# Will this change to a Trainium2 kernel pass its check?

The kernel runs 3 model parts in a row (pythia, gemma, granited) on the 8 cores of one Trainium2 chip. It is written with Tile and Bass and kept as a source tree under src/, which a build step joins into one file. The check builds it, runs it in the instruction-level simulator with the race detector on, and compares the outputs with a reference. The source before the change passes.

## The change

~~~diff
--- /dev/null
+++ b/src/gemma/gated.py
@@ -0,0 +1,39 @@
+from src.common.env import ACT, ALU, BF16, P
+from src.gemma import config as c
+from src.gemma import plan
+from src.gemma.mlp import TILES
+BANKS = 2
+def semaphores(env):
+    return {name: env.tc.alloc_semaphore(f"gated_{name}") for name in ("pe", "act", "dve")}
+def run(env, half, s):
+    nc, a, gm = env.nc, env.arena, env.state["gm"]
+    sems = gm.setdefault("gated", None) or semaphores(env)
+    gm["gated"] = sems
+    pe, act, dve = sems["pe"], sems["act"], sems["dve"]
+    names = [f"gemma_w_gate{s}", f"gemma_w_up{s}"]
+    weights = [env.stream.get(name) for name in names]
+    h2, hid = gm["h2"][half], gm["hid", half]
+    toks = h2[:].rearrange("f r k (a p) -> f k a r p", a=2)
+    acc = [env.state["acc"].next("gm_gated", [P, 2, 256]) for _ in range(BANKS)]
+    g = [a.sb("gm_gelu", [P, 256], BF16, plan.GELU_AT[n]) for n in range(BANKS)]
+    read = [h2[:], *(page[0][:] for w in weights for page in w.pages)]
+    done = {(pe, 2 * TILES): read, (act, TILES): [], (dve, TILES): [hid[:], *(t[:] for t in acc + g)]}
+    with env.tc.tile_critical(name=f"gated{half}{s}", done=done):
+        for m in range(TILES):
+            bank, gate = acc[m % BANKS], g[m % BANKS]
+            if m >= BANKS:
+                nc.tensor.wait_ge(dve, m - BANKS + 1)
+            for j, w in enumerate(weights):
+                for k in range(c.KT):
+                    last = nc.tensor.matmul(bank[:, j], lhsT=w.at(k, slice(m * P, m * P + P)), rhs=toks[:, k], start=k == 0, stop=k == c.KT - 1)
+                last.then_inc(pe, 1)
+            if m >= BANKS:
+                nc.scalar.wait_ge(dve, m - BANKS + 1)
+            nc.scalar.wait_ge(pe, 2 * m + 1)
+            nc.scalar.activation(out=gate[:], in_=bank[:, 0], func=ACT.Gelu_apprx_tanh).then_inc(act, 1)
+            nc.vector.wait_ge(act, m + 1)
+            nc.vector.wait_ge(pe, 2 * m + 2)
+            nc.vector.tensor_tensor(out=hid[:, TILES * s + m, :], in0=bank[:, 1], in1=gate[:], op=ALU.mult).then_inc(dve, 1)
+    if half:
+        env.stream.done(*names)
+
--- a/src/gemma/sequence.py
+++ b/src/gemma/sequence.py
@@ -5,7 +5,7 @@
 from src.gemma import config as c
 from src.gemma import mlp as products
 from src.gemma import owner as rows
-from src.gemma import plan, qkv
+from src.gemma import gated, plan, qkv
 from src.granited import attention as gr_attention
 from src.granited import plan as gr_plan
 from src.granited import residual as gr_residual
@@ -62,11 +62,13 @@
     stream.pump(after=st["mark"])
     for p in publish:
         p.store()
-    finish(second, products.gate_up(env, 1, 1))
+    finish(second)
+    gated.run(env, 1, 1)
     st["ex"].close()
     gr_residual.open_entry(env)
     gr_tables.build(env)
-    finish(products.gate_up(env, 0, 2), products.gate_up(env, 1, 2))
+    gated.run(env, 0, 2)
+    gated.run(env, 1, 2)
     stream.give(plan.GELU_AT[0], arena.G)
 def down(env):
     st, stream = env.state, env.stream
~~~

## Review

The change moves three gate and up product blocks into hand-synchronised critical sections in src/gemma/gated.py. This look, from the hunks of src/gemma/sequence.py, asks what order surrounds the replaced calls.

~~~text
$ cat -n src/gemma/sequence.py | sed -n '1,80p'
1	from itertools import chain
2	from src.common import arena, owner, rank0
3	from src.common.order import finish, step, weave
4	from src.gemma import attention as att
5	from src.gemma import config as c
6	from src.gemma import mlp as products
7	from src.gemma import owner as rows
8	from src.gemma import plan, qkv
9	from src.granited import attention as gr_attention
10	from src.granited import plan as gr_plan
11	from src.granited import residual as gr_residual
12	from src.granited import tables as gr_tables
13	from src.pythia import config as py_config
14	def tick(env, at, pages):
15	    return lambda n: env.stream.tick(pages, env.state["mark"]) if n == at else None
16	def attention(env):
17	    st, stream = env.state, env.stream
18	    own = st["own_chain"]
19	    qkv.start(env)
20	    weave(qkv.run(env, 0), (own[1], 3, 1), after=tick(env, 3, 3))
21	    halves = [att.run(env, half) for half in range(2)]
22	    values = qkv.values(env, 0)
23	    step(values)
24	    step(own[1])
25	    step(halves[0])
26	    finish(values, own[1])
27	    step(halves[0])
28	    rows.arrive(env)
29	    st["ex"].close()
30	    st["publish0"] = [rank0.Publish(env, half, py_config.KT, env.outs[0]) for half in range(2)]
31	    rows.open_round(env, "h2", c.D, arena.G2, "b", [p.every for p in st["publish0"]])
32	    qkv.turn_values(env, 0)
33	    finish(halves[0], products.attention_out(env, 0))
34	    middle = st["gm_middle"] = [rows.middle(env, half) for half in range(2)]
35	    step(middle[0])
36	    weave(qkv.run(env, 1), (middle[0], 2, 1), after=tick(env, 2, 3))
37	    values = qkv.values(env, 1)
38	    step(values)
39	    step(middle[0])
40	    step(halves[1])
41	    finish(middle[0], values)
42	    step(halves[1])
43	    stream.give(arena.G, arena.RECV)
44	    qkv.turn_values(env, 1)
45	    finish(halves[1], products.attention_out(env, 1))
46	    rows.arrive(env, block=True)
47	    step(middle[1])
48	def mlp(env):
49	    st, stream = env.state, env.stream
50	    middle, publish = st["gm_middle"], st["publish0"]
51	    stream.give(arena.NT, gr_plan.ENTRY_AT)
52	    gr_tables.fetch(env)
53	    send = chain(*(publish[half].send(lambda: st["ex"], st[f"y0{half}"], owner.ROWS_AT) for half in range(2)))
54	    pages = {0: 3, 3: 6}
55	    weave(products.gate_up(env, 0, 0), (middle[1], 3, 1), after=lambda n: stream.tick(pages.get(n, 0), st["mark"]))
56	    weave(products.gate_up(env, 0, 1), (middle[1], 0, 1), (send, 0, 1))
57	    finish(middle[1], send)
58	    rows.arrive(env)
59	    second = products.gate_up(env, 1, 0)
60	    step(second)
61	    stream.paced = False
62	    stream.pump(after=st["mark"])
63	    for p in publish:
64	        p.store()
65	    finish(second, products.gate_up(env, 1, 1))
66	    st["ex"].close()
67	    gr_residual.open_entry(env)
68	    gr_tables.build(env)
69	    finish(products.gate_up(env, 0, 2), products.gate_up(env, 1, 2))
70	    stream.give(plan.GELU_AT[0], arena.G)
71	def down(env):
72	    st, stream = env.state, env.stream
73	    finish(products.down(env, 0))
74	    leave = st["leave"] = [rows.leave(env, half) for half in range(2)]
75	    def first():
76	        yield from leave[0]
77	        gr_residual.send_entry(env)
78	    first = first()
79	    step(first)
80	    keys = gr_attention.turn_keys(env, 0)
~~~

The printed lines 55 to 70 show the order, with the three replaced blocks finished at lines 65 and 69 and stream.give at 70; what finish does lies in src/common/order.py and stays unread. This look, from the import of TILES in the diff, asks how the old gate_up allocates accumulators, gelu tiles and weights.

~~~text
$ cat -n src/gemma/mlp.py | sed -n '1,75p'
1	from src.common import arena
2	from src.common.env import ACT, ALU, BF16, P
3	from src.common.pages import Load, rows_of
4	from src.gemma import config as c
5	from src.common.products import accumulate
6	from src.common.evac import copy
7	from src.gemma import plan
8	CHUNK = 384
9	TILES = CHUNK // P
10	def o_loads(env):
11	    return [Load("gemma_o", 2, 1, c.D, rows_of(env.ins["gemma_w_o"].rearrange("(k p) n -> p k n", p=P)), run=c.RUN)]
12	def mlp_loads(env):
13	    def cols(name, s, k, n):
14	        src = env.ins[name][:, s * n : (s + 1) * n].rearrange("(k p) n -> p k n", p=P)
15	        return Load(f"{name}{s}", k, k // 3, n, rows_of(src), run=c.RUN if n > CHUNK else 0)
16	    pairs = [cols(name, s, c.KT, CHUNK) for s in range(c.FF // CHUNK) for name in ("gemma_w_gate", "gemma_w_up")]
17	    return pairs + [cols("gemma_w_down", s, c.FF // P, 2 * CHUNK) for s in range(c.D // CHUNK // 2)]
18	def loads(env):
19	    return o_loads(env) + mlp_loads(env)
20	def rows_out(env, half, name, kt, lhs, rhs, done=lambda s: None):
21	    st = env.state
22	    part = st["gm"][f"part{half}"] = env.arena.sb(f"{name}{half}", [P, 2, c.D], BF16, plan.PART_AT[name][half])
23	    for s in range(c.D // CHUNK):
24	        for a in range(2):
25	            toks = slice(P * a, P * a + P)
26	            acc = st["acc"].next(name, [P, CHUNK])
27	            env.state["mark"] = accumulate(env, acc[:], ((lhs(k, toks), rhs(k, s)) for k in range(kt)))
28	            copy(env, a, part[:, a, s * CHUNK : (s + 1) * CHUNK], acc[:])
29	        if half:
30	            done(s)
31	        yield
32	def attention_out(env, half):
33	    mixt, w = env.state["gm"]["mixt"][:, :, 256 * half : 256 * half + 256], env.stream.get("gemma_o")
34	    yield from rows_out(env, half, "gm_part", 2, lambda k, toks: mixt[:, k, toks], lambda k, s: w.at(k, slice(s * CHUNK, (s + 1) * CHUNK)))
35	    if half:
36	        env.stream.done("gemma_o")
37	def gate_up(env, half, s):
38	    st, a = env.state, env.arena
39	    gm = st["gm"]
40	    if s == 0:
41	        gm["hid", half] = a.sb(f"gm_hid{half}", [P, c.FF // P, 256], BF16, plan.HID_AT[half])
42	    toks = gm["h2"][half][:].rearrange("f r k (a p) -> f k a r p", a=2)
43	    names = [f"gemma_w_gate{s}", f"gemma_w_up{s}"]
44	    for m in range(TILES):
45	        acc = st["acc"].next("gm_gu", [P, 2, 256])
46	        for j, name in enumerate(names):
47	            w = env.stream.get(name)
48	            env.state["mark"] = accumulate(env, acc[:, j], ((w.at(k, slice(m * P, m * P + P)), toks[:, k]) for k in range(c.KT)))
49	            if j == 0:
50	                yield
51	        out = gm["hid", half][:, TILES * s + m, :]
52	        gelu(env, out, acc[:, 0], acc[:, 1], m % 2)
53	        yield
54	    if half:
55	        env.stream.done(*names)
56	def gelu(env, out, gate, up, turn):
57	    g = env.arena.sb("gm_gelu", [P, 256], BF16, plan.GELU_AT[turn])
58	    env.nc.scalar.activation(out=g[:], in_=gate, func=ACT.Gelu_apprx_tanh)
59	    env.nc.vector.tensor_tensor(out=out, in0=up, in1=g[:], op=ALU.mult)
60	def down(env, half):
61	    hid, get = env.state["gm"]["hid", half], env.stream.get
62	    def done(s):
63	        if s % 2:
64	            env.stream.done(f"gemma_w_down{s // 2}")
65	    def rhs(k, s):
66	        return get(f"gemma_w_down{s // 2}").at(k, slice((s % 2) * CHUNK, (s % 2 + 1) * CHUNK))
67	    yield from rows_out(env, half, "gm_down", c.FF // P, lambda k, toks: hid[:, k, toks], rhs, done)
~~~

Lines 37 to 59 of src/gemma/mlp.py show one acc.next per m of three, alternating gelu tiles by m % 2, and a mark after each accumulate, which the new file does not set. From st["acc"].next, this look asks where accumulator banks come from.

~~~text
$ cat -n src/common/banks.py | sed -n '1,40p'
1	from src.common.env import F32
2	ALL = dict(acc=[0, 1, 2, 3], tp=[4, 5], att=[6, 7])
3	NARROW = dict(acc=[0, 1], own=[2, 3])
4	def use(env, plan):
5	    env.state.update({name: Banks(env.arena, banks) for name, banks in plan.items()})
6	class Banks:
7	    def __init__(self, arena, banks):
8	        self.arena, self.banks, self.turn = arena, banks, 0
9	    def next(self, name, shape, dtype=F32):
10	        bank = self.banks[self.turn % len(self.banks)]
11	        self.turn += 1
12	        return self.arena.bank(name, bank, shape, dtype)
~~~

Lines 9 to 12 of src/common/banks.py rotate through the listed banks and return the tile that arena.bank makes. From that call and a.sb in the diff, this look asks how tiles are placed.

~~~text
$ cat -n src/common/arena.py | sed -n '1,60p'
1	from src.common.env import BF16, F32
2	BANK = 2048
3	KB = 1024
4	CONSTS = {"common": (0, 4 * KB), "pythia": (4 * KB, 9 * KB), "gemma": (9 * KB, 14 * KB), "granited": (4 * KB, 9 * KB)}
5	ACT0 = 14 * KB
6	X = ACT0
7	NT = X + 24 * KB
8	HA = NT + 20 * KB
9	G = HA + 20 * KB
10	RECV = G + 18 * KB
11	RING = RECV + 10 * KB
12	G2 = 173 * KB
13	RING_END = G2
14	END = G2 + 18 * KB
15	class Arena:
16	    def __init__(self, tc, stack):
17	        self.sbuf = stack.enter_context(tc.sbuf_pool(name="arena", bufs=1))
18	        self.psum = stack.enter_context(tc.psum_pool(name="banks", bufs=1))
19	        self.top = {layer: start for layer, (start, _) in CONSTS.items()}
20	    def sb(self, name, shape, dtype, at):
21	        return self.sbuf.tile(list(shape), dtype, name=name, tag=f"{name}@{at}", offset=at)
22	    def bank(self, name, bank, shape, dtype=F32):
23	        return self.psum.tile(list(shape), dtype, name=name, tag=f"{name}@{bank}", offset=bank * BANK)
24	    def const(self, layer, name, shape, dtype):
25	        at = self.top[layer]
26	        self.top[layer] = at + bytes_of(shape, dtype)
27	        assert self.top[layer] <= CONSTS[layer][1], (name, self.top[layer])
28	        return self.sb(f"{layer}_{name}", shape, dtype, at)
29	def bytes_of(shape, dtype):
30	    size = 2 if dtype == BF16 else 4
31	    for n in shape[1:]:
32	        size *= n
33	    return (size + 31) // 32 * 32
~~~

The bank list is NARROW or ALL depending on the phase, and which one applies is not shown yet. From gated.py's tile_critical and alloc_semaphore, this look asks where else in src they are used and with which done arguments.

~~~text
$ grep -rnE 'tile_critical|alloc_semaphore|banks\.use|use\(env|wait_ge|sem_clear' src
src/pythia/sequence.py:52:    banks.use(env, banks.NARROW)
src/pythia/sequence.py:60:    banks.use(env, banks.ALL)
src/schedule.py:19:        banks.use(env, banks.ALL)
src/common/banks.py:4:def use(env, plan):
src/common/stream.py:11:        self.sems, self.turn = [env.tc.alloc_semaphore(f"page{n}") for n in range(SEMS)], 0
src/common/stream.py:54:            with self.env.tc.tile_critical(name=f"load_{load.name}_{lo}", done={(sem, 16 * len(jobs)): [tile]}) as section:
~~~

Tiles sit at fixed offsets with tags by name and offset, banks hold 2048 bytes each, and the one other critical section is src/common/stream.py:54, whose done maps a pair to a tile list. From the diff's done dictionary, this look asks where the library defines tile_critical.

~~~text
$ grep -rnE 'tile_critical|done_sems|def alloc_semaphore|critical.*done|done.*critical' lib/concourse
(library or docs, not printed)
~~~

The search pointed to lib/concourse/tile_rust.pyi, where line 849 defines tile_critical, with alloc_semaphore at line 734 of the same file. From the diff's done dictionary, this look asks what done promises.

~~~text
$ cat -n lib/concourse/tile_rust.pyi | sed -n '846,925p'
(library or docs, not printed)
~~~

Those lines give only the signature with done as pairs mapped to access patterns, so its promises were not shown. From that signature, this look asks which documentation lines state entry order, what done covers, and the rule for semaphore values across sections.

~~~text
$ grep -rnE 'done=|tile_critical.*(enter|exit|entry|section|done)|alloc_semaphore|semaphores? .*(section|critical|start|zero|clear)' docs
(library or docs, not printed)
~~~

The hits pointed to docs/trainium-docs/programming-models/02-tile.md lines 118 to 180: values count from section entry, so sharing semaphores over sections is supported. From that hit, this look asks what entry waits for under done, and when each listed tile counts as finished.

~~~text
$ cat -n docs/trainium-docs/programming-models/02-tile.md | sed -n '116,182p'
(library or docs, not printed)
~~~

The page answers it: listed tiles finish at their value, Tile adds entry waits per accessed tensor, and left-out written tensors keep drains. From env.stream.get, w.pages and env.stream.done in the diff, this look asks what page[0] is and whether get loads.

~~~text
$ cat -n src/common/stream.py | sed -n '1,80p'
1	from src.common import arena, order
2	from src.common.env import BF16, P
3	from src.common.pages import Weight
4	SEMS = 16
5	SMALL = 4096
6	class Stream:
7	    def __init__(self, env):
8	        self.env = env
9	        self.free = [(arena.RING, arena.RING_END)]
10	        self.queue, self.held = [], {}
11	        self.sems, self.turn = [env.tc.alloc_semaphore(f"page{n}") for n in range(SEMS)], 0
12	        self.paced = False
13	    def add(self, loads):
14	        for load in loads:
15	            self.held[load.name] = Weight(load)
16	            self.queue += [(load, lo) for lo in range(0, load.rows, load.per)]
17	        self.flow()
18	    def give(self, base, end):
19	        self.free.append((base, end))
20	    def room(self, size):
21	        if size > SMALL:
22	            self.free = merged(self.free)
23	        n = next((n for n, (a, b) in enumerate(self.free) if b - a >= size), None)
24	        if n is None:
25	            return None
26	        a, b = self.free[n]
27	        self.free[n : n + 1] = [(a + size, b)] if b - a > size else []
28	        return a
29	    def flow(self):
30	        if not self.paced:
31	            self.pump()
32	    def tick(self, pages, after):
33	        self.pump(pages, after)
34	    def pump(self, pages=None, after=None):
35	        while self.queue and pages != 0:
36	            load, lo = self.queue[0]
37	            hi = min(load.rows, lo + load.per)
38	            shape = [P, hi - lo, load.width]
39	            size = arena.bytes_of(shape, BF16)
40	            at = self.room(size)
41	            if at is None:
42	                return
43	            self.queue.pop(0)
44	            pages = pages and pages - 1
45	            tile = self.env.arena.sb(f"w_{load.name}_{lo}", shape, BF16, at)
46	            self.held[load.name].pages.append((tile, at, size))
47	            jobs = []
48	            for part, src in load.pieces(tile[:], lo, hi):
49	                width = part.shape[-1]
50	                run = load.run or width
51	                jobs += [(part[..., n : min(n + run, width)], src[..., n : min(n + run, width)]) for n in range(0, width, run)]
52	            sem = self.sems[self.turn % SEMS]
53	            self.turn += 1
54	            with self.env.tc.tile_critical(name=f"load_{load.name}_{lo}", done={(sem, 16 * len(jobs)): [tile]}) as section:
55	                if after:
56	                    order.follow(self.env, section, after.ins)
57	                    after = None
58	                for part, src in jobs:
59	                    self.env.nc.sync.dma_start(out=part, in_=src).then_inc(sem, 16)
60	    def get(self, name):
61	        w = self.held[name]
62	        assert len(w.pages) == -(-w.load.rows // w.load.per), (name, len(w.pages), self.queue[:1], self.free)
63	        return w
64	    def done(self, *names):
65	        for name in names:
66	            for _, at, size in self.held.pop(name).pages:
67	                self.give(at, at + size)
68	        self.flow()
69	def merged(free):
70	    out = []
71	    for a, b in sorted(free):
72	        if out and out[-1][1] == a:
73	            a = out.pop()[0]
74	        out.append((a, b))
75	    return out
~~~

Lines 45 to 68 of src/common/stream.py answer it: page[0] is the whole page tile, get looks up the weight and loads nothing, and done returns ranges for new loads in listed sections. From GELU_AT, hid, h2 and matmul in the diff, this look asks about placements, neighbours and matmul arguments.

~~~text
$ grep -rnE '(GELU|HID|ENTRY|PART|H2|ROWS|SENT|TABLE|Y|BACK)[A-Z0-9]*_AT\b.*=|GELU_AT|HID_AT|ENTRY_AT|"h2"|\.matmul\(|def accumulate|def open_round|def open_entry|"mark"\]' src
src/pythia/mlp.py:15:    hid = st["py_hid"] = env.arena.sb("hid", [P, c.FF // P, c.T], BF16, plan.HID_AT)
src/pythia/mlp.py:23:            nc.tensor.matmul(acc[:], lhsT=w.at(k, slice(at, at + P)), rhs=st["py_h_m"][:, k, :], start=k == 0, stop=k == c.KT - 1)
src/pythia/plan.py:7:HID_AT = HA
src/pythia/plan.py:9:PART_AT = [NT, NT + 10240]
src/pythia/attention.py:17:    nc.tensor.matmul(s[:, 0:n], lhsT=st["py_qkt"][:, h, q_cols], rhs=st["py_qkt"][:, c.HEADS + h, 0:n], start=True, stop=False)
src/pythia/attention.py:18:    nc.tensor.matmul(s[:, q_cols], lhsT=env.consts.ident[:], rhs=env.consts.causal[:], start=False, stop=True)
src/pythia/qkv.py:54:                        nc.tensor.matmul(acc[j][ch][:], lhsT=st["py_h_a"][:, k, toks], rhs=weight.at(k, slice(ch * w, (ch + 1) * w)), start=k == 0, stop=k == c.KT - 1)
src/gemma/owner.py:4:def open_round(env, name, width, at, stream, others=()):
src/gemma/owner.py:41:    yield from spread(env, x2[:], "g_m", gm["h2"][half])
src/gemma/mlp.py:27:            env.state["mark"] = accumulate(env, acc[:], ((lhs(k, toks), rhs(k, s)) for k in range(kt)))
src/gemma/mlp.py:41:        gm["hid", half] = a.sb(f"gm_hid{half}", [P, c.FF // P, 256], BF16, plan.HID_AT[half])
src/gemma/mlp.py:42:    toks = gm["h2"][half][:].rearrange("f r k (a p) -> f k a r p", a=2)
src/gemma/mlp.py:48:            env.state["mark"] = accumulate(env, acc[:, j], ((w.at(k, slice(m * P, m * P + P)), toks[:, k]) for k in range(c.KT)))
src/gemma/mlp.py:57:    g = env.arena.sb("gm_gelu", [P, 256], BF16, plan.GELU_AT[turn])
src/gemma/sequence.py:15:    return lambda n: env.stream.tick(pages, env.state["mark"]) if n == at else None
src/gemma/sequence.py:31:    rows.open_round(env, "h2", c.D, arena.G2, "b", [p.every for p in st["publish0"]])
src/gemma/sequence.py:51:    stream.give(arena.NT, gr_plan.ENTRY_AT)
src/gemma/sequence.py:55:    weave(products.gate_up(env, 0, 0), (middle[1], 3, 1), after=lambda n: stream.tick(pages.get(n, 0), st["mark"]))
src/gemma/sequence.py:62:    stream.pump(after=st["mark"])
src/gemma/sequence.py:70:    stream.give(plan.GELU_AT[0], arena.G)
src/gemma/sequence.py:82:    weave(products.down(env, 1), (first, 2, 1), (keys, 0, 1), after=lambda n: stream.tick(4, st["mark"]) if n in (1, 3) else None)
src/gemma/plan.py:9:HID_AT = [HA, HA + 4608]
src/gemma/plan.py:10:GELU_AT = [HA + 17408, HA + 18432]
src/gemma/plan.py:12:PART_AT = {"gm_part": [NT, NT + 10240], "gm_down": [G2, G2 + 9216]}
src/gemma/qkv.py:20:        env.state["mark"] = accumulate(env, acc[:, m], ((w.at(k, slice(m * P, m * P + P)), toks[:, k]) for k in range(c.KT)))
src/common/products.py:1:def accumulate(env, out, terms):
src/common/products.py:4:        last = env.nc.tensor.matmul(out, lhsT=lhs, rhs=rhs, start=n == 0, stop=n == len(terms) - 1)
src/common/owner.py:8:ROWS_AT = arena.X + 13312
src/common/owner.py:9:X_ROWS_AT = [arena.X + 13312, arena.X + 18432]
src/common/owner.py:10:LAST_ROWS_AT = arena.G2 + 7168
src/common/owner.py:18:                env.state["mark"] = env.nc.tensor.matmul(ps[:, j, 16 * a : 16 * a + 16], lhsT=recv[:, a, P * (lo + j) : P * (lo + j + 1)], rhs=env.consts.token[:], start=True, stop=True)
src/granited/sequence.py:11:        for base, end in ((owner.KEEP_AT[0], plan.SMALL_AT), (plan.ENTRY_AT, arena.HA), (arena.RECV, arena.RING), arena.CONSTS["gemma"]):
src/granited/plan.py:2:ENTRY_AT = NT + 16384
src/granited/attention.py:36:        nc.tensor.matmul(sel[:, d // 2, :, d % 2], lhsT=st["sel"][:, d].rearrange("p h s e -> p (h s e)"), rhs=raw[:], start=True, stop=True)
src/granited/attention.py:54:        nc.tensor.matmul(scores[:, b], lhsT=kt[:, b, :], rhs=bd[:, b], start=True, stop=True)
src/granited/attention.py:63:    nc.tensor.matmul(s[:, c.PAST :], lhsT=prod[:].rearrange("e b g -> e (b g)"), rhs=env.consts.ones[0:64, 0:1], start=True, stop=True)
src/granited/attention.py:82:    nc.tensor.matmul(wide[:].rearrange("e b g -> e (b g)"), lhsT=env.consts.ones[:, 0:64], rhs=diag[:], start=True, stop=True)
src/granited/attention.py:87:        nc.tensor.matmul(out[:, b], lhsT=v.at(b), rhs=pt[:, b], start=True, stop=True)
src/granited/residual.py:36:def open_entry(env):
src/granited/residual.py:38:    every = env.state["entry"] = env.arena.sb("gr_entry", [P, CORES, c.KT, 16], BF16, plan.ENTRY_AT)
(43 lines in all)
~~~

The lines give hid at HA and HA + 4608, gelu tiles at HA + 17408 and HA + 18432; h2 gets arena.G2 as its base (sequence.py line 31, parameter at of open_round), where plan.py line 12 also puts gm_down; the body of open_round was not printed. The diff lets ACT read bank[:, 0] at pe 2m + 1 while PE fills bank[:, 1]. Which documentation lines govern a read and a matmul in one PSUM bank?

~~~text
$ grep -rnE '[Ss]ame (2 ?Ki?B )?(PSUM )?bank|one PSUM bank|single PSUM bank|PSUM bank.*(collision|race|concurrent|while|read|fault)|bank.*(at the same time|simultaneous)' docs
(library or docs, not printed)
~~~

The hits answer it: docs/trainium-docs/memories/02-psum.md lines 11 and 187 forbid a PE write and an ACT read of one bank and quadrant at once, and 02-tile.md line 303 says that Tile serializes such a pair when both accesses are within one tensor. The section loses that guard. Does the check report the unordered bank access?

## Verdict

1. The change puts three gate/up blocks into sections with hand-written waits; Tile adds no waits between the instructions of a body (02-tile.md line 118).
2. Banks: acc is [P, 2, 256] F32, 2048 bytes, one bank (arena.py lines 2 and 23). Gate and up are its halves. The old gelu was traced after both products (mlp.py lines 47 to 52), and outside a section Tile orders a matmul write and an ACT read in one bank of one tensor (02-tile.md line 303), so ACT waited for the up matmuls.
3. Now ACT waits for pe >= 2m + 1, the gate product alone. PE goes straight on to write bank[:, 1] while ACT reads bank[:, 0], in all partitions. Nothing orders the two: this is a PSUM bank collision (02-psum.md lines 11 and 187). It fires already at m = 0; a wait for 2m + 2 would cover both products.
4. Reuse at m = 2: PE and ACT wait for dve >= 1, and DVE had waited for ACT; closed.
5. Counts: the body adds 6, 3 and 3, the listed values, with one engine per semaphore; later sections count from entry (02-tile.md lines 147 and 157); closed.
6. Pages are listed whole at pe 6 (stream.py lines 45, 46 and 54); hid, acc and g are listed at dve 3; closed. Gelu offsets are 1024 apart for 512 bytes; closed between them.
7. h2 has its base at arena.G2, where gm_down is placed later (sequence.py line 31, plan.py line 12); the order of that reuse was not traced, but h2 is listed at pe 6, so weighed as small. That the race detector reports step 3 is likely; it weighs most.

Forecast: data race.

## The check

~~~text
tile_stack_pythia_gemma_granited.py: 43 modules, 1668 lines
E   concourse.bass_interp.WorkerRaceCondition: Worker process crashed during simulation: 1 (exit code 1), 2 (exit code 1), 3 (exit code 1), 4 (exit code 1), 5 (exit code 1), 6 (exit code 1), 7 (exit code 1), 8 (exit code 1)
E   Worker 1 raised bass_rust.PsumBankConflict: PSUM bank conflict (core 0): Activation READ(gm_gated_4129) and the earlier PE WRITE(gm_gated_4129) both use PSUM bank 3, partitions 0-31, and nothing orders them: the earlier instruction is PE instruction #3697 and engine Activation is only synchronized with PE instructions through #3694. Two engines may not access one 2048-byte PSUM bank within the same 32-partition quadrant at the same time, reads included and whether or not their bytes overlap (here partitions 0-127 on PE and 0-127 on Activation): the bank is one single-ported RAM per partition and the hardware does not arbitrate. On trn2 the NEFF runs to completion and NRT reports TRAINIUM_NC_ERROR_TYPE_PSUM_COLLISION (NRT_EXEC_COMPLETED_WITH_ERR, code 1004), a colliding read can return corrupted data and a colliding Activation or DVE write is mostly dropped; measured for every pairing of a PE write, an Activation read or write and a DVE read or write in one block, clean across quadrants and across banks. Order the two with a semaphore wait, or put them on different banks. (neuron-
E   Prior Instruction I-4155 :  PE Matmult out=[dt.float32@gm_gated_4129_set+256:[[512, 128], [1, 256]]] in=[dt.bfloat16@h21_2085_set+64:[[4608, 128], [16, 2], [576, 8], [1, 16]], dt.bfloat16@w_gemma_w_up1_0_2733_set+768:[[2304, 128], [1, 128]]] start_tensor_calc=False stop_tensor_calc=False tile_size=(128, 128) tile_position=(0, 0)  layer=timed_kernel
E   Current Instruction I-4172 : ACT Activation wait:S[DVE_88]>=385 out=[dt.bfloat16@gm_gelu_4131_set:[[256, 128], [1, 256]]] in=[dt.float32@gm_gated_4129_set:[[512, 128], [1, 256]], 0, 1, 0] func=ActivationFunctionType.Gelu_apprx_tanh  update:S[gated_act]++1 layer=timed_kernel
E   Prior WRITE AP: PhysicalAccessPattern(ap=[[512, 128], [1, 256]], offset=256, dtype=dt.float32, dynamic_ap_info=None, memref='gm_gated_4129', memsetref='gm_gated_4129_set', shape_register=None, bass_ap=None)
E   Current READ AP: PhysicalAccessPattern(ap=[[512, 128], [1, 256]], offset=0, dtype=dt.float32, dynamic_ap_info=None, memref='gm_gated_4129', memsetref='gm_gated_4129_set', shape_register=None, bass_ap=None)
E   Prior Instruction Traceback:
E     File "test_sim_stack_pythia_gemma_granited.py", line 1161, in test_tile_stack_pythia_gemma_granited
E       _rtest()
E     File "test_sim_stack_pythia_gemma_granited.py", line 867, in test_tile_stack_pythia_gemma_granited
E       _ret = tile_stack_pythia_gemma_granited_kernel(tc, ins, outs)
E     File "src/main.py:8, in tile_stack_pythia_gemma_granited_kernel
E       schedule__run(tc, ins, outs)
E     File "src/schedule.py:27, in schedule__run
E       gemma_sequence__mlp(env)
E     File "src/gemma/sequence.py:66, in gemma_sequence__mlp
E       gemma_gated__run(env, 1, 1)
E     File "src/gemma/gated.py:28, in gemma_gated__run
E       last = nc.tensor.matmul(bank[:, j], lhsT=w.at(k, slice(m * common_env__P, m * common_env__P + common_env__P)), rhs=toks[:, k], start=k == 0, stop=k == gemma_config__KT - 1)
E   Current Instruction Traceback:
E     File "test_sim_stack_pythia_gemma_granited.py", line 1161, in test_tile_stack_pythia_gemma_granited
E       _rtest()
E     File "test_sim_stack_pythia_gemma_granited.py", line 867, in test_tile_stack_pythia_gemma_granited
E       _ret = tile_stack_pythia_gemma_granited_kernel(tc, ins, outs)
E     File "src/main.py:8, in tile_stack_pythia_gemma_granited_kernel
E       schedule__run(tc, ins, outs)
E     File "src/schedule.py:27, in schedule__run
E       gemma_sequence__mlp(env)
E     File "src/gemma/sequence.py:66, in gemma_sequence__mlp
E       gemma_gated__run(env, 1, 1)
E     File "src/gemma/gated.py:33, in gemma_gated__run
E       nc.scalar.activation(out=gate[:], in_=bank[:, 0], func=common_env__ACT.Gelu_apprx_tanh).then_inc(act, 1)
E   (The other workers' errors are in this exception's `raised`, and on stderr.)
1 failed
~~~

## Finding the cause

The result answers the question: the simulator names a PSUM bank conflict on bank 3 between the ACT read at src/gemma/gated.py line 33 and the PE write at line 28. Does raising the ACT wait to both products of the tile order the two?

The message PsumBankConflict names ACT reading gm_gated_4129 at offset 0 (src/gemma/gated.py line 33) and PE writing the same tensor at offset 256 (line 28), both in bank 3. The tile [P, 2, 256] in F32 fills the 2048 bytes of one bank. PE increments pe once after the gate product and once after the up product. ACT waits for pe >= 2 * m + 1, the gate product alone, so the matmuls into bank[:, 1] run while ACT reads bank[:, 0]. A bank is single-ported, so disjoint bytes do not help. The old code had the order from Tile, which serializes a matmul write and an ACT read of one bank within a tensor. The added line nc.scalar.wait_ge(pe, 2 * m + 1) waits for the gate product alone; the value 2 * m + 2 covers both products.

~~~diff
--- a/src/gemma/gated.py
+++ b/src/gemma/gated.py
@@ -29,7 +29,7 @@
                 last.then_inc(pe, 1)
             if m >= BANKS:
                 nc.scalar.wait_ge(dve, m - BANKS + 1)
-            nc.scalar.wait_ge(pe, 2 * m + 1)
+            nc.scalar.wait_ge(pe, 2 * m + 2)
             nc.scalar.activation(out=gate[:], in_=bank[:, 0], func=ACT.Gelu_apprx_tanh).then_inc(act, 1)
             nc.vector.wait_ge(act, m + 1)
             nc.vector.wait_ge(pe, 2 * m + 2)
~~~

The check likely passes. ACT then reads a bank after both products, DVE reads it after ACT, and PE returns to it after dve >= m - 1, so each bank has one user at a time. The other bank keeps PE busy meanwhile. The unread placement of h2 is the remaining risk.

~~~text
tile_stack_pythia_gemma_granited.py: 43 modules, 1668 lines
Relative error of output 0 in the simulator: 4.062e-03
Relative error of output 1 in the simulator: 6.366e-03
Relative error of output 2 in the simulator: 7.547e-03
1 passed
~~~

## Why

In src/gemma/gated.py each accumulator gm_gated is a [P, 2, 256] F32 tile that fills one 2048-byte PSUM bank. ACT waited for pe >= 2 * m + 1, the gate product alone, and then read bank[:, 0], while nothing ordered that read with the matmuls writing bank[:, 1]. The simulator raised PsumBankConflict on bank 3 for lines 33 and 28. The patch changed that one wait to 2 * m + 2, which covers the up product too, and the check passed.

To carry away: an ACT read of one half of a bank, unordered with PE writes to the other half, failed although the bytes were disjoint; before the change and in the version that passed, the read came ordered after both products.

Read before the verdict: src/gemma/sequence.py:1-80, src/gemma/mlp.py:1-75, src/common/banks.py:1-40, src/common/arena.py:1-60, lib/concourse/tile_rust.pyi:846-925, docs/trainium-docs/programming-models/02-tile.md:116-182, src/common/stream.py:1-80.
